# Will this change to a Trainium2 kernel pass its check?

The kernel runs 3 model parts in a row (gptneo, yuan, nllbd) on the 8 cores of one Trainium2 chip. It is written with Tile and Bass and kept as a source tree under src/, which a build step joins into one file. The check builds it, runs it in the instruction-level simulator with the race detector on, and compares the outputs with a reference. The source before the change passes.

## The change

~~~diff
--- a/src/common/memory.py
+++ b/src/common/memory.py
@@ -2,11 +2,12 @@
 from src.common.types import F32, U8
 class Memory:
     def __init__(self, nc):
-        self.nc, self.placed = nc, {}
+        self.nc, self.placed, self.named = nc, {}, set()
         slab = nc.alloc_sbuf_tensor("arena", [128, TOP], U8)
         self.base = nc.lookup_mls(slab).memorylocations[0].addr
         self.banks = [nc.alloc_psum_tensor(f"bank{i}", [128, 512], F32) for i in range(8)]
     def __getitem__(self, name):
+        self.named.add(name)
         if name not in self.placed:
             if name in SBUF:
                 at, shape, dtype = SBUF[name]
@@ -23,4 +24,8 @@
         dims = "abc"[: len(shape)]
         sizes = dict(zip(dims, shape))
         return flat[:, :n].rearrange(f"p ({' '.join(dims)}) -> p {' '.join(dims)}", **sizes)
+    def touched(self):
+        names = sorted(self.named)
+        banks = {PSUM[n][0] for n in names if n in PSUM}
+        return [self.placed[n] for n in names if n in SBUF] + [self.banks[b][:] for b in sorted(banks)]
 
--- a/src/main.py
+++ b/src/main.py
@@ -22,8 +22,12 @@
             schedule.run(core)
         with tc.tile_critical(name="decode", sync_engine=EngineType.Pool):
             schedule.decode(core)
-        with tc.tile_critical(name="finish", sync_engine=EngineType.Pool):
+        done = {}
+        mem.named.clear()
+        with tc.tile_critical(name="finish", sync_engine=EngineType.Pool, done=done):
             schedule.finish(core)
+            nc.gpsimd.nop().then_inc(core.sem["n_end"], 1)
+            done[core.sem["n_end"], 1] = mem.touched()
         tc.no_sync_barrier()
     nc.sync.dma_start(outs[0][:, :], mem["y0"].rearrange("p r f -> p (r f)"))
     for c in range(2):
--- a/src/nllbd/plan.py
+++ b/src/nllbd/plan.py
@@ -3,7 +3,7 @@
 from src.yuan.plan import NEXT, SOURCES
 SEMS = ["n_gb", "n_rows", "n_rowa", "n_rowv", "n_mem", "n_meme", "n_pay", "n_payt", "n_paye", "n_payc", "n_stat", "n_u", "n_post"]
 SEMS += ["n_flip", "n_flipe", "n_sc", "n_max", "n_exp", "n_prob", "n_pt", "n_pte", "n_ptv", "n_mix", "n_mixe", "n_x", "n_xc", "n_xs"]
-SEMS += ["n_ht", "n_hida", "n_hidv", "n_dn", "n_dna", "n_dnv", "n_y2", "n_y2e", "n_clear", "n_y1_left", "n_y2_left"]
+SEMS += ["n_ht", "n_hida", "n_hidv", "n_dn", "n_dna", "n_dnv", "n_y2", "n_y2e", "n_end", "n_clear", "n_y1_left", "n_y2_left"]
 SLOTS = [f"n_pay_{s}" for s in SITES] + ["n_mix_a", "n_mix_c", "n_parts"]
 REMOTE = ["n_y1_first", "n_y2_first"]
 MEM, W_CK, W_CV = (SOURCES + i for i in range(3))
~~~

## Review

The change gives the finish critical a done map with semaphore n_end and a list of touched tiles. The question here is how src/main.py opens the criticals, what precedes them and what follows the last barrier.

~~~text
$ cat -n src/main.py | sed -n '1,60p'
1	from concourse.mybir import EngineType
2	from src import schedule
3	from src.common import exchange
4	from src.common.core import Core
5	ALL = ("core_a", "core_b", "hbm")
6	def input_shard_spec():
7	    cols, rows, vec = (None, ALL), (ALL, None), (ALL,)
8	    spec = {"gptneo_w_up": cols, "gptneo_b_up": vec, "gptneo_b_down": vec, "gptneo_w_down": rows}
9	    spec |= {f"yuan_w_{n}": cols for n in "qkv"}
10	    spec |= {f"yuan_{n}_past": (None, ALL, None, None) for n in "kv"}
11	    for n in ("q", "k", "v", "o", "cq", "ck", "cv", "co", "up", "down"):
12	        spec[f"nllbd_w_{n}"] = rows if n == "down" else cols
13	        spec[f"nllbd_b_{n}"] = vec
14	    return spec
15	def tile_stack_gptneo_yuan_nllbd_kernel(tc, ins, outs):
16	    nc = tc.nc
17	    core = Core(tc, ins, schedule.SEMS, schedule.REMOTE)
18	    mem = core.mem
19	    with exchange.opened(core, schedule.SLOTS) as cc:
20	        core.open(cc, schedule.SLOTS)
21	        with tc.tile_critical(name="layers"):
22	            schedule.run(core)
23	        with tc.tile_critical(name="decode", sync_engine=EngineType.Pool):
24	            schedule.decode(core)
25	        with tc.tile_critical(name="finish", sync_engine=EngineType.Pool):
26	            schedule.finish(core)
27	        tc.no_sync_barrier()
28	    nc.sync.dma_start(outs[0][:, :], mem["y0"].rearrange("p r f -> p (r f)"))
29	    for c in range(2):
30	        half = outs[1][:, 1024 * c : 1024 * c + 1024].rearrange("p (r f) -> p r f", r=8)
31	        nc.sync.dma_start(half, mem["y1"][:, :, 128 * c : 128 * c + 128])
32	    nc.scalar.dma_start(outs[2][:, :], mem["y2"].rearrange("p r f -> p (r f)"))
~~~

The added helper reads mem.placed and mem.named. The question here is which files src/ holds, so that the schedule and the memory tables can be located.

~~~text
$ wc -l src/*
    1 src/NAME
  206 src/build.py
  129 src/common/arena.py
   19 src/common/consts.py
   10 src/common/core.py
   30 src/common/exchange.py
   25 src/common/flip.py
   25 src/common/memory.py
   16 src/common/norm.py
    9 src/common/products.py
    9 src/common/softmax.py
    9 src/common/stream.py
    5 src/common/types.py
   40 src/common/vectors.py
    7 src/common/warm.py
    5 src/gptneo/config.py
   24 src/gptneo/down.py
   22 src/gptneo/norm.py
   17 src/gptneo/plan.py
   21 src/gptneo/reduce.py
   26 src/gptneo/up.py
   32 src/main.py
   46 src/nllbd/attend.py
   11 src/nllbd/config.py
   32 src/nllbd/ffn.py
   42 src/nllbd/norm.py
   22 src/nllbd/plan.py
   36 src/nllbd/prepare.py
   18 src/nllbd/queries.py
   26 src/nllbd/reduce.py
   26 src/nllbd/residual.py
   39 src/nllbd/sources.py
   94 src/schedule.py
    5 src/yuan/config.py
   31 src/yuan/keys.py
   28 src/yuan/output.py
   24 src/yuan/plan.py
   27 src/yuan/project.py
   51 src/yuan/rotary.py
   20 src/yuan/scores.py
   42 src/yuan/softmax.py
   29 src/yuan/values.py
 1336 total
~~~

The file list shows src/schedule.py ends at line 94. The question here is what its last lines, 81 to 94, hold for finish.

~~~text
$ cat -n src/schedule.py | sed -n '81,94p'
81	    attend.run(core, 1)
82	    prepare.rows(core, 2)
83	    warm.run(core, 2, "warm", w)
84	    residual.add(core, 1)
85	    norms.send(core, 2, mem["n_x"], mem["n_x_bf"])
86	    residual.keep(core, 1)
87	    exchange.settle(core, "n_y1")
88	def finish(core):
89	    w = core.mem["n_w_qkv"].rearrange("p r n -> p (r n)")[:, 0:512]
90	    warm.run(core, 8, "warm", w)
91	    norms.project(core, 2)
92	    ffn.run(core)
93	    warm.run(core, 9, "n_rowp", w)
94	    total.run(core)
~~~

The change relies on the done argument of tile_critical. The question here is which pages of docs mention the done argument, tile_critical or the no_sync_barrier.

~~~text
$ grep -rnE 'done=|tile_critical|no_sync_barrier' docs
(library or docs, not printed)
~~~

The file list shows src/common/arena.py has 129 lines. The question here is what lines 81 to 129 hold of the SBUF and PSUM tables.

~~~text
$ cat -n src/common/arena.py | sed -n '81,129p'
81	    "y_mix_own": (R8 + 36 * KB + 512, (2, 128), BF),
82	    "y1_own": (R8 + 37 * KB, (256,), BF),
83	    "y0_res": (R8 + 37 * KB + 512, (2, 128), BF),
84	    "x_own": (R8 + 38 * KB, (256,), BF),
85	    "vrow": (R8 + 38 * KB + 512, (128,), BF),
86	    "mask": (R8 + 38 * KB + 768, (128,), BF),
87	    "ident": (R8 + 39 * KB, (128,), BF),
88	    "ones": (R8 + 39 * KB + 256, (128,), BF),
89	    "cs": (R8 + 39 * KB + 512, (2, 64), BF),
90	    "vec": (R8 + 40 * KB, (96,), F32),
91	    "vec_bf": (R8 + 40 * KB + 384, (96,), BF),
92	    "small": (R8 + 40 * KB + 576, (40,), F32),
93	    "half": (R8 + 40 * KB + 736, (1,), F32),
94	    "gown": (R8 + 40 * KB + 768, (3,), F32),
95	}
96	SBUF = REGIONS | GPTNEO | YUAN | NLLBD | KEPT
97	PSUM = {
98	    "vec_p": (7, (96,), BF),
99	    "cs_p": (7, (128,), F32),
100	    **{f"t{i}": (i, (4, 128), BF) for i in range(4)},
101	    **{f"g_dn{i}": (i, (2, 256), F32) for i in range(4)},
102	    **{f"g_up{i}": (4 + i, (4, 128), F32) for i in range(2)},
103	    "g_y0": (6, (256,), F32),
104	    **{f"y_kt{i}": ((4, 5, 7)[i], (2, 512), BF) for i in range(3)},
105	    "y_qk": (6, (4, 2, 64), F32),
106	    "y_v": (0, (256,), F32),
107	    "y_tp": (1, (6, 128), BF),
108	    "y_sn": (1, (2, 128), F32),
109	    "y_pn": (1, (128,), F32),
110	    **{f"y_sc{i}": (2 + i, (4, 4, 32), F32) for i in range(2)},
111	    **{f"y_mx{i}": ((0, 6)[i], (128,), F32) for i in range(2)},
112	    **{f"y_y1{c}": ((2, 5)[c], (128,), F32) for c in range(2)},
113	    "n_u0": (0, (256,), F32),
114	    "n_u1": (4, (256,), F32),
115	    "n_mx": (0, (128,), F32),
116	    "n_payp": (1, (128,), BF),
117	    "n_qp": (1, (128,), BF),
118	    "n_kp": (5, (128,), BF),
119	    **{f"n_htp{c}": ((1, 5)[c], (2, 128), BF) for c in range(2)},
120	    **{f"n_sc{h}": (2 + h, (384,), F32) for h in range(2)},
121	    **{f"n_dn{h}": (2 + h, (512,), F32) for h in range(2)},
122	    **{f"n_pt{h}": (4 + h, (3, 128), BF) for h in range(2)},
123	    "n_rowp": (6, (512,), F32),
124	    **{f"n_memp{c}": ((4, 5, 7)[c], (8, 128), BF) for c in range(3)},
125	    "n_memk": (5, (384,), F32),
126	    "n_memv": (6, (3, 128), F32),
127	    "n_y": (7, (128,), F32),
128	    "warm": (5, (512,), F32),
129	}
~~~

The grep pointed to docs/trainium-docs/programming-models/02-tile.md for critical sections. The question here is what done demands and when drains remain.

~~~text
$ cat -n docs/trainium-docs/programming-models/02-tile.md | sed -n '114,186p'
(library or docs, not printed)
~~~

Lines 88 to 94 of src/schedule.py show that finish runs warm, norms.project, ffn and total. The question here is which engines and tiles src/nllbd/reduce.py uses and what the last instructions wait for.

~~~text
$ cat -n src/nllbd/reduce.py | sed -n '1,26p'
1	from src.common import products
2	from src.common.exchange import ARRIVED, settle, to_first
3	from src.common.types import F32
4	from src.common.vectors import WIDTHS, first
5	def run(core):
6	    nc, mem, sem = core.nc, core.mem, core.sem
7	    pe, dve, pool = nc.tensor, nc.vector, nc.gpsimd
8	    acc, at = mem["n_y"], first(WIDTHS, "nllbd_b_down")
9	    pe.wait_ge(sem["n_xc"], 4)
10	    products.row(core, acc, mem["brow"][0:1, at : at + 128])
11	    products.add(core, acc, [mem["n_x_bf"]])
12	    pe.wait_ge(sem["n_x"], 2)
13	    products.add(core, acc, [mem["n_x_lo"]])
14	    pe.wait_ge(sem["n_parts"], ARRIVED)
15	    products.add(core, acc, [mem["n_parts"][:, r, :] for r in range(8)], stop=True).then_inc(sem["n_y2"], 1)
16	    dve.wait_ge(sem["n_y2"], 1)
17	    dve.tensor_copy(mem["n_y2_own"], acc).then_inc(sem["n_y2e"], 1)
18	    pool.wait_ge(sem["n_y2e"], 1)
19	    to_first(core, mem["y2"], mem["n_y2_own"], "n_y2")
20	    settle(core, "n_y2")
21	    pool.wait_ge(sem["sent"], 144)
22	def clear(core):
23	    pool, mem, sem = core.nc.gpsimd, core.mem, core.sem
24	    pool.wait_ge(sem["y_out"], 1)
25	    for name in ("y1", "y2"):
26	        pool.memset(mem[name].bitcast(F32), 0.0).then_inc(sem["n_clear"], 1)
~~~

Lines 19 and 20 of src/main.py open an exchange around the criticals. The question here is what src/common/exchange.py does on exit and in settle.

~~~text
$ cat -n src/common/exchange.py | sed -n '1,30p'
1	from concourse.libnrt import CoreAddress
2	from concourse.replica_groups import get_dma_mask_from_physical, logical_to_physical_core_id
3	SLOTS = ["sent"]
4	ARRIVED = 16
5	LANDING = ["g_got", "y0", "y_mix", "n_got", "n_mixes", "n_parts"]
6	FIRST_ARRIVED = 3 * 16 + 4 * 8
7	def opened(core, slots):
8	    return core.tc.collective(replica_groups=[list(range(8))], sems=len(slots), shared_outs=[core.mem[n] for n in LANDING])
9	def gather(core, out, own, arrived, sent):
10	    slot = core.slot
11	    core.cc.remote_dma_broadcast_einops(out, own, remote_sem=slot[arrived], local_sem=slot[sent], repeat="R p f -> S p R f")
12	def scatter(core, out, parts, arrived, sent):
13	    slot = core.slot
14	    core.cc.remote_dma_broadcast_einops(out, parts, remote_sem=slot[arrived], local_sem=slot[sent], rearrange="R p S f -> S p R f")
15	def arms(core):
16	    for arm in core.nc.gpsimd.switch_core_id():
17	        rank = arm.logical % 8
18	        first = logical_to_physical_core_id(arm.logical - rank, arm.node_id_4)
19	        yield rank, get_dma_mask_from_physical(int(arm) % 128, first), CoreAddress.from_physical(first)
20	def to_first(core, out, own, name):
21	    pool, sem = core.nc.gpsimd, core.sem
22	    for rank, mask, to in arms(core):
23	        if rank:
24	            pool.remote_dma(out[:, rank], own, sem[name + "_first"], sem[name + "_left"], to.pnc, to.rid, mask)
25	        else:
26	            pool.tensor_copy(out[:, 0], own)
27	def settle(core, name):
28	    pool, sem = core.nc.gpsimd, core.sem
29	    for rank, mask, _ in arms(core):
30	        pool.wait_ge(sem[name + ("_left" if rank else "_first")], mask.bit_count() if rank else FIRST_ARRIVED)
~~~

Lines 19 to 21 of src/nllbd/reduce.py end the section on Pool. On rank 0, src/common/exchange.py line 26 is a tensor_copy without then_inc. The question here is whether docs say when a later nop increments relative to earlier work.

~~~text
$ grep -rnE '\bnop\b|nop\(' docs
(library or docs, not printed)
~~~

The grep pointed to docs/trainium-docs/memories/02-psum.md lines 210 to 214: unless strict ordering is forced, a trailing nop can increment once earlier instructions are dispatched, so it signals no completion. The question here is the full rule, GpSimd included.

~~~text
$ cat -n docs/trainium-docs/memories/02-psum.md | sed -n '204,220p'
(library or docs, not printed)
~~~

Line 93 of src/schedule.py calls warm with n_rowp, which src/common/arena.py line 123 puts in bank 6. The question here is whether src/common/warm.py leaves bank 6 out of the touched list for that call.

~~~text
$ cat -n src/common/warm.py | sed -n '1,7p'
1	from src.common.arena import PSUM
2	from src.common.types import F32
3	def run(core, n, bank, data):
4	    pe, mem = core.nc.tensor, core.mem
5	    out = mem.in_bank(PSUM[bank][0], (512,), F32)
6	    for _ in range(n):
7	        pe.matmul(out, mem["ident"], data, start=True, stop=True)
~~~

Whether a reader of a listed tile waits for a kept drain stays open. Does the check report a race on y2, on the core that takes the rank 0 arm?

## Verdict

1. The change gives the section finish a done map: a Pool nop adds 1 to n_end, and that value stands for the tiles from mem.touched().
2. Before, without done, 02-tile.md has an access after the exit that conflicts with the body wait, by default, for the body's engines to finish. A DMA or a handshake started in the body is left to the kernel to wait for.
3. On rank 0, to_first (exchange.py line 26) writes y2[:, 0] with a Pool tensor_copy without then_inc. settle and the wait for sent at 144 (reduce.py lines 20 and 21) wait for transfers, not for that copy. 02-psum.md calls a nop a sequencer instruction that, unless strict ordering is forced, waits only until earlier instructions are dispatched, so n_end proves no completion. main.py line 32 reads y2 on the scalar queue, likely behind n_end >= 1 alone.
4. Other ranks: remote_dma reads n_y2_own, and settle waits for n_y2_left, which covers that send.
5. Count: the body adds 1 to n_end, the listed value; the lines read show no other increment.
6. Bank 6: warm.py line 5 takes it by in_bank, so the n_rowp warm call (schedule.py line 93) leaves it unlisted. 02-tile.md says that drains then stay, with a warning. Whether the reader of the listed y2 waits for them is open; if it does, the kernel passes.
7. Most weight: step 3, likely a data race on y2.

Forecast: data race.

## The check

~~~text
tile_stack_gptneo_yuan_nllbd.py: 40 modules, 1180 lines
E   concourse.bass_interp.WorkerRaceCondition: Worker process crashed during simulation: 1 (exit code 1)
E   Worker 1 raised bass_rust.RaceCondition: Single-core race (core 0)
E   READ(timed_kernel/y2_1667) without proper synchronization with prior op WRITE(timed_kernel/y2_1667) which is Pool instruction #34, but this READ is only synchronized with Pool instructions through #33. The current op is SDMA packets on HWDGE queue of Activation (qActDynamicHW) engines 0,1,2,3,4,5,6,7,8,9,10,11,12,13,14,15 (#27 on engine 0).
E   Prior Instruction I-4149 :  PL TensorCopy out=[dt.bfloat16@timed_kernel/y2_1667_set:[[1024, 128], [1, 128]]] in=[dt.bfloat16@timed_kernel/n_y2_own_4136_set:[[128, 128], [1, 128]]]  layer=timed_kernel
E   Current Instruction I-6198 : ACT DMACopy wait:S[n_end]>=1 out=[dt.bfloat16@out_2_set:[[1024, 128], [1, 1024]]] in=[dt.bfloat16@timed_kernel/y2_1667_set:[[1024, 128], [1, 1024]]] queue=qActDynamicHW mode=Copy oob_is_err=True cce_op=AluOpType.bypass single_packet=False ant_dge_precooked=True  update:S[DMAHW1_88]+=16 layer=timed_kernel
E   Prior WRITE AP: PhysicalAccessPattern(ap=[[1024, 128], [1, 128]], offset=0, dtype=dt.bfloat16, dynamic_ap_info=None, memref='timed_kernel/y2_1667', memsetref='timed_kernel/y2_1667_set', shape_register=None, bass_ap=None)
E   Current READ AP: PhysicalAccessPattern(ap=[[1024, 128], [1, 1024]], offset=0, dtype=dt.bfloat16, dynamic_ap_info=None, memref='timed_kernel/y2_1667', memsetref='timed_kernel/y2_1667_set', shape_register=None, bass_ap=None)
E   Shadow view of prior WRITE:283
E   Shadow view of current READ:1748
E   Prior Instruction Traceback:
E     File "test_sim_stack_gptneo_yuan_nllbd.py", line 1161, in test_tile_stack_gptneo_yuan_nllbd
E       _rtest()
E     File "test_sim_stack_gptneo_yuan_nllbd.py", line 867, in test_tile_stack_gptneo_yuan_nllbd
E       _ret = tile_stack_gptneo_yuan_nllbd_kernel(tc, ins, outs)
E     File "src/main.py:28, in tile_stack_gptneo_yuan_nllbd_kernel
E       schedule__finish(core)
E     File "src/schedule.py:94, in schedule__finish
E       nllbd_reduce__run(core)
E     File "src/nllbd/reduce.py:19, in nllbd_reduce__run
E       common_exchange__to_first(core, mem["y2"], mem["n_y2_own"], "n_y2")
E     File "src/common/exchange.py:26, in common_exchange__to_first
E       pool.tensor_copy(out[:, 0], own)
E   Current Instruction Traceback:
E     File "test_sim_stack_gptneo_yuan_nllbd.py", line 1161, in test_tile_stack_gptneo_yuan_nllbd
E       _rtest()
E     File "test_sim_stack_gptneo_yuan_nllbd.py", line 867, in test_tile_stack_gptneo_yuan_nllbd
E       _ret = tile_stack_gptneo_yuan_nllbd_kernel(tc, ins, outs)
E     File "src/main.py:36, in tile_stack_gptneo_yuan_nllbd_kernel
E       nc.scalar.dma_start(outs[2][:, :], mem["y2"].rearrange("p r f -> p (r f)"))
E   caused by RuntimeError: in instruction I-6198: OpDebugInfo(OpDebugInfoData { op_name: None, tensorizer_id: None, filename: Some("tile_stack_gptneo_yuan_nllbd.py"), lineno: Some(1180), bass_funcname: Some("tile_stack_gptneo_yuan_nllbd_kernel"), kernel_name: Some("test_tile_stack_gptneo_yuan_nllbd:timed_kernel"), 
1 failed
~~~

## Finding the cause

The check reports a race on y2: the ACT DMA waits for n_end >= 1 alone, and the Pool TensorCopy of exchange.py line 26 lies past what it is synchronized with. The question here is whether check.log also warns of kept drains or tensors left out of done.

~~~text
$ grep -rnE '[Ww]arn|done=|drain|leaves out|left out' check.log
1:WARNING: tile_critical section (traced at src/main.py:27) still waits and drains, because done= leaves out bank6
121:WARNING  concourse:_compat.py:1116 tile_critical section (traced at src/main.py:27) still waits and drains, because done= leaves out bank6
~~~

The check settled that the wait is on n_end alone. The question here is what a drain on one engine takes and returns, so that an increment can hang on it.

~~~text
$ cat -n lib/concourse/bass_primitives_rust.pyi | sed -n '165,205p'
(library or docs, not printed)
~~~

check.log line 1 answers that the section still waits and drains because done leaves out bank6, yet the y2 DMA waits for n_end alone. The stub gives drain a BassInstruction, so an increment can hang on it. Does a Pool drain that carries the increment order the copy before the DMA?

The message names the Pool TensorCopy of src/common/exchange.py line 26, which writes y2[:, 0] in the rank 0 arm, and the ACT DMA of src/main.py line 36, which reads y2 after waiting for n_end >= 1 alone. The copy carries no increment. The settle wait and the wait for sent count transfers, and the added nop is a sequencer instruction that raises n_end once the copy has been dispatched, not when it has finished. The added line nc.gpsimd.nop().then_inc, with y2 listed in done at that value, set the race off: Tile then waits for n_end in place of the end of the section. The drains that stay because bank6 is unlisted are not what the DMA waits for. A Pool drain finishes the copy before the increment.

~~~diff
--- a/src/main.py
+++ b/src/main.py
@@ -26,7 +26,7 @@
         mem.named.clear()
         with tc.tile_critical(name="finish", sync_engine=EngineType.Pool, done=done):
             schedule.finish(core)
-            nc.gpsimd.nop().then_inc(core.sem["n_end"], 1)
+            nc.gpsimd.drain().then_inc(core.sem["n_end"], 1)
             done[core.sem["n_end"], 1] = mem.touched()
         tc.no_sync_barrier()
     nc.sync.dma_start(outs[0][:, :], mem["y0"].rearrange("p r f -> p (r f)"))
~~~

The build accepts the drain, n_end rises after the rank 0 copy into y2, and the race on y2 is gone. The kernel likely passes. The warning that done leaves out bank6 stays, since warm.py still takes that bank without naming it.

~~~text
tile_stack_gptneo_yuan_nllbd.py: 40 modules, 1180 lines
Relative error of output 0 in the simulator: 2.730e-03
Relative error of output 1 in the simulator: 3.998e-03
Relative error of output 2 in the simulator: 6.328e-03
1 passed
~~~

## Why

In the changed src/main.py, done lists y2 at n_end 1, and a Pool nop raises n_end. On rank 0, to_first (src/common/exchange.py line 26) writes y2[:, 0] with a Pool tensor_copy without an increment. By docs/trainium-docs/memories/02-psum.md, unless strict ordering is forced, a nop waits only until earlier instructions are dispatched, whereas a drain holds until its engine is fully idle. The ACT DMA reading y2 waited for n_end >= 1, and the run reported a RaceCondition against that copy. With only the nop replaced by a drain carrying the same increment, the kernel passed.

The read of y2 raced when its wait rested on a nop's increment behind the copy; it held with a drain's increment there and, before the change, with a section without done.

Read before the verdict: src/main.py:1-60, src/schedule.py:81-94, src/common/arena.py:81-129, docs/trainium-docs/programming-models/02-tile.md:114-186, src/nllbd/reduce.py:1-26, src/common/exchange.py:1-30, docs/trainium-docs/memories/02-psum.md:204-220, src/common/warm.py:1-7.
